# Will this change to a Trainium2 kernel pass its check?

The kernel runs 3 model parts in a row (gte, moonl, ernie) on the 8 cores of one Trainium2 chip. It is written with Tile and Bass and kept as a source tree under src/, which a build step joins into one file. The check builds it, runs it in the instruction-level simulator with the race detector on, and compares the outputs with a reference. The source before the change passes.

## The change

~~~diff
--- a/src/common/exchange.py
+++ b/src/common/exchange.py
@@ -8,4 +8,7 @@
     send(cc, sem, out, mine, "repeat", "R p f -> S p R f")
 def scatter(cc, sem, out, mine):
     send(cc, sem, out, mine, "rearrange", "R p S f -> S p R f")
+def credit(cc, sem):
+    told = cc.remote_sem_update_broadcast(cc.sems[sem])
+    cc.wait_inc(cc.sems[sem], told.ins.remote_sem_inc(), block_collective=True)
 
--- a/src/ernie/load.py
+++ b/src/ernie/load.py
@@ -44,7 +44,8 @@
             else:
                 nc.vector.wait_ge(s.pe[0], i + 1)
                 nc.vector.tensor_copy(p.kt[:, u, :], both[:, 0:1408]).then_inc(s.dve[0], 1)
-        done[(s.pe[0], n)] = whole(*(p.k[u] for u in seqs), c.ident, *a.pair[2:4])
+        done[(s.pe[0], n)] = whole(*(p.k[u] for u in seqs), c.ident, *a.pair[2 : 2 + min(2, n)])
         done[(s.dve[0], (n + 1) // 2)] = whole(p.kt, a.pair[2])
-        done[(s.act[0], n // 2)] = whole(p.kt, a.pair[3])
+        if n > 1:
+            done[(s.act[0], n // 2)] = whole(p.kt, a.pair[3])
 
--- a/src/ernie/mix.py
+++ b/src/ernie/mix.py
@@ -18,6 +18,7 @@
     parts, stat, done = p.z_all[:].rearrange("p (b g) (k i) -> p g b k i", g=2, k=8), a.bank(2)[:, 0:24], {}
     with tc.tile_critical(name="ernie_norm", done=done):
         clock.keep(nc, c, a.bank(3), 4)
+        nc.sync.wait_ge(s.dve[0], 1)
         nc.vector.tensor_tensor(p.z[:].rearrange("p k (b i) -> p b k i", b=4), parts[:, 0], parts[:, 1], OP.add).then_inc(s.dve[0], 1)
         nc.scalar.wait_ge(s.dve[0], 1)
         nc.scalar.activation(p.sq[:], p.z[:], ACT.Square).then_inc(s.act[0], 1)
--- a/src/gte/attend.py
+++ b/src/gte/attend.py
@@ -4,8 +4,8 @@
 from src.gte.config import SCALE, TILE_COL, TILE_ROWS
 from src.gte.project import GROUPS, angles, chunk
 OP, ACT, AX = mybir.AluOpType, mybir.ActivationFunctionType, mybir.AxisListType
-LATE_BANK = (6, 7, 6, 7, 6, 7)
-ORDER = "S0 S1 L0 S2 L1 T0 S3 L2 T1 S4 L3 T2 S5 L4 T3 L5 S6 M0 M1 M2 T4 S7 M3 T5 S8 M4 T6 M5 T7 M6 T8 M7 M8"
+LATE_BANK = (6, 7, 6, 4, 7, 6)
+ORDER = "L0 L1 S0 S1 L3 S2 T0 S3 L2 T1 S4 L4 T2 S5 L5 T3 S6 M0 M1 M2 T4 S7 M3 T5 S8 M4 T6 M5 T7 M6 T8 M7 M8"
 PARTS = ((0, 3, 6, slice(0, 320)), (1, 6, 7, slice(0, 320)), (2, 8, 6, slice(0, 256)), (2, 9, 7, slice(256, 320)))
 def tile_scores(nc, p, a, s, n):
     h, i = n // 3, n % 3
@@ -20,8 +20,8 @@
     last.then_inc(s.pe[0], 1)
 def late_projection(nc, c, p, a, s, n):
     bank = a.bank(LATE_BANK[n])
-    if n >= 2:
-        nc.tensor.wait_ge((s.dve[3], s.dve[3], s.dve[3], s.act[2])[n - 2], (2, 4, 6, 1)[n - 2])
+    if n in (2, 4, 5):
+        nc.tensor.wait_ge(s.dve[3], {2: 2, 4: 4, 5: 6}[n])
     if n < 3:
         chunk(nc, p, bank[:, 0:320], GROUPS[n][1], GROUPS[n][2], 1).then_inc(s.pe[3], 1)
         return
@@ -39,6 +39,8 @@
     rows, out, one = TILE_ROWS[i], turned_tile(a, n), dict(stop=True, skip_group_check=True)
     q = slice(TILE_COL[i], TILE_COL[i] + rows)
     nc.tensor.wait_ge(s.dve[1], n + 1)
+    if n == 0:
+        nc.tensor.wait_ge(s.act[2], 1)
     if n < 7:
         nc.tensor.wait_ge(s.act[0], n)
     for j in range(5):
@@ -103,13 +105,14 @@
     for k in range(1, 4):
         scaled(nc, p, a, s, k)
 def weights(nc, p, a, s):
+    values(nc, p, a, s, 0)
     for n in range(9):
         h, i = n // 3, n % 3
         nc.scalar.wait_ge(s.pe[1], n + 1)
         out = p.pt[h][:, :, TILE_COL[i] : TILE_COL[i] + TILE_ROWS[i]]
         nc.scalar.activation(out, turned_tile(a, n), ACT.Exp, scale=SCALE).then_inc(s.act[0], 1)
-        if n in (1, 2, 3):
-            values(nc, p, a, s, n - 1)
+        if n in (1, 2):
+            values(nc, p, a, s, n)
         for k in ((0,) if n == 4 else (1,) if n == 6 else (2, 3) if n == 8 else ()):
             h, tiles, bank, cols = PARTS[k]
             nc.scalar.wait_ge(s.pe[2], tiles)
@@ -138,7 +141,7 @@
         done[(s.pe[0], 9)] = whole(*p.qz, *p.kt, *a.pair[0:2])
         done[(s.pe[1], 9)] = whole(*p.qz, *p.kt, c.ones, *p.diag, *a.pair[0:3])
         done[(s.pe[2], 9)] = whole(p.va, *p.pt, a.pair[3])
-        done[(s.pe[3], 6)] = whole(p.wk, p.wq, p.wv, p.xt, p.xq, p.bv, a.pair[3])
+        done[(s.pe[3], 6)] = whole(p.wk, p.wq, p.wv, p.xt, p.xq, p.bv, *a.pair[2:4])
         done[(s.dve[0], 9)] = whole(p.negm, *a.pair[0:2])
         done[(s.dve[1], 9)] = whole(c.ident, p.negm, *p.diag)
         done[(s.dve[2], 2)] = whole(p.mix_send[0])
@@ -147,5 +150,5 @@
         done[(s.pool[0], 2)] = whole(p.kt[1], *p.t)
         done[(s.act[0], 9)] = whole(*p.pt, *a.pair[0:3])
         done[(s.act[1], 8)] = whole(*p.rec, a.pair[3])
-        done[(s.act[2], 3)] = whole(p.va, a.pair[3])
+        done[(s.act[2], 3)] = whole(p.va, *a.pair[2:4])
 
--- a/src/gte/project.py
+++ b/src/gte/project.py
@@ -1,6 +1,7 @@
 from concourse import mybir
 from src.common import stream
 from src.common.order import whole
+from src.gte.rows import half
 OP = mybir.AluOpType
 GROUPS = ((0, "k", slice(0, 320)), (2, "k", slice(320, 640)), (4, "q", slice(0, 320)))
 def chunk(nc, p, out, what, cols, m):
@@ -10,8 +11,21 @@
     return last
 def angles(p, what):
     return (p.bcol[:, 3:6], p.cst) if what == "k" else (p.bcol[:, 0:3], p.csq)
+def turn_angles(nc, c, p, a, s, pid):
+    for i in range(2):
+        bank = a.bank_bf(5 + i)[:, 0:640]
+        for t in range(5):
+            last = nc.tensor.transpose(bank[:, 128 * t : 128 * t + 128], p.cs4[:, i, t, :], c.ident[:])
+        last.then_inc(s.pe[2], 1)
+        out = p.cst[:, i : i + 1, :].rearrange("p o (s i) -> p o s i", i=80)
+        nc.scalar.wait_ge(s.pe[2], 1 + i)
+        nc.scalar.copy(out[:, 0, :, 64:80], bank[:, 0:128].rearrange("p (s i) -> p s i", i=16)).then_inc(s.act[0], 1)
+        nc.scalar.copy(out[:, 0, :, 0:64], bank[:, 128:640].rearrange("p (s i) -> p s i", i=64)).then_inc(s.act[0], 1)
+    nc.vector.wait_ge(s.act[0], 4)
+    nc.vector.tensor_copy(p.csq[:].rearrange("p k (s i) -> p k s i", i=40), half(p.cst[:], pid)).then_inc(s.dve[2], 1)
 def turns(nc, p, a, s):
     stt = nc.vector.scalar_tensor_tensor
+    nc.vector.wait_ge(s.dve[2], 2)
     for g, (first, what, cols) in enumerate(GROUPS):
         b, cs = angles(p, what)
         t = p.t[2 * (g % 2) : 2 * (g % 2) + 2]
@@ -34,8 +48,7 @@
     last.then_inc(s.pe[1], 1)
     nc.vector.wait_ge(s.pe[1], 1)
     nc.vector.tensor_copy(p.bcol[:], a.bank(7)[:, 0:6]).then_inc(s.dve[2], 1)
-    nc.vector.wait_ge(s.dve[2], 1)
-def run(tc, nc, c, p, a, s, loads):
+def run(tc, nc, c, p, a, s, pid, loads):
     done = {}
     with tc.tile_critical(name="gte_project", done=done):
         stream.issue(nc, s.load, loads)
@@ -43,15 +56,20 @@
         nc.gpsimd.memset(p.va[:, :, :, 64:128], 1.0).then_inc(s.pool[1], 1)
         for first, what, cols in GROUPS:
             for i, m in enumerate((0, 2)):
+                if first + i == 5:
+                    nc.tensor.wait_ge(s.act[0], 2)
                 chunk(nc, p, a.bank(first + i)[:, 0:320], what, cols, m).then_inc(s.pe[0], 1)
                 if first == i == 0:
                     biases(nc, c, p, a, s)
+                    turn_angles(nc, c, p, a, s, pid)
         turns(nc, p, a, s)
         done[(s.pe[0], 6)] = whole(p.wk, p.wq, p.xt, p.xq, *a.pair[0:3])
         done[(s.dve[0], 4)] = whole(*a.pair[0:2])
-        done[(s.dve[0], 6)] = whole(p.bcol, p.cst, p.csq, a.pair[2])
+        done[(s.dve[0], 6)] = whole(p.cst, p.csq, a.pair[2])
         done[(s.pe[1], 1)] = whole(p.brow, c.ones, a.pair[3])
-        done[(s.dve[2], 1)] = whole(p.bcol, a.pair[3])
+        done[(s.pe[2], 2)] = whole(p.cs4, c.ident, *a.pair[2:4])
+        done[(s.act[0], 4)] = whole(p.cst, *a.pair[2:4])
+        done[(s.dve[2], 2)] = whole(p.bcol, p.csq, a.pair[3])
         done[(s.dve[1], 1)] = whole(p.qz[0])
         done[(s.dve[1], 2)] = whole(p.qz[1], *p.t)
         done[(s.pool[0], 2)] = whole(p.kt[0], *p.t)
--- a/src/gte/rows.py
+++ b/src/gte/rows.py
@@ -12,6 +12,8 @@
 def own_order(t, ap):
     blocks = ap.rearrange("p k (s i) -> p k s i", i=80)
     return blocks[:, :, :, 64:80] if t == 0 else blocks[:, :, 2 * t - 2 : 2 * t, 0:64]
+def half(ap, pid):
+    return ap.rearrange("p k (s i) -> p k s i", i=80)[:, :, :, bass.ds(40 * (pid % 2), 40)]
 def split(t, ap):
     return ap.rearrange("p k (s i) -> p k s i", i=16 if t == 0 else 64)
 def swap_halves(engine, w):
@@ -37,16 +39,6 @@
         else:
             nc.vector.wait_ge(turned, t + 1)
             nc.vector.tensor_copy(out, src).then_inc(s.dve[0], 1)
-    nc.tensor.wait_ge(ready, 5)
-    for i in range(2):
-        bank = a.bank_bf(5 + i)[:, 0:640]
-        for t in range(5):
-            last = nc.tensor.transpose(bank[:, 128 * t : 128 * t + 128], p.cs4[:, i, t, :], c.ident[:])
-        last.then_inc(turned, 1)
-        out = p.cst[:, i : i + 1, :].rearrange("p o (s i) -> p o s i", i=80)
-        nc.scalar.wait_ge(turned, 6 + i)
-        nc.scalar.copy(out[:, 0, :, 64:80], bank[:, 0:128].rearrange("p (s i) -> p s i", i=16)).then_inc(s.act[0], 1)
-        nc.scalar.copy(out[:, 0, :, 0:64], bank[:, 128:640].rearrange("p (s i) -> p s i", i=64)).then_inc(s.act[0], 1)
 def spread_angles(nc, p, s):
     cos, sin = (p.cs4[:, i].rearrange("p t (h two e) -> p t h two e", two=2, e=32) for i in range(2))
     flat = p.cs4[:, 0].rearrange("p t (q e) -> p t q e", e=32)
@@ -71,11 +63,9 @@
     for half, t in ((slice(64, 128), p.qz[0]), (slice(0, 64), p.qz[1]), (slice(64, 128), p.qz[2]), (slice(64, 128), p.kt[1]), (slice(0, 128), p.negm)):
         nc.vector.memset(t[half, :], 0.0).then_inc(s.dve[2], 1)
 def pick(nc, p, s, pid):
-    nc.vector.wait_ge(s.act[0], 6)
+    nc.vector.wait_ge(s.act[0], 2)
     nc.vector.wait_ge(s.dve[0], 3)
-    half = lambda ap: ap.rearrange("p k (s i) -> p k s i", i=80)[:, :, :, bass.ds(40 * (pid % 2), 40)]
-    nc.vector.tensor_copy(p.xq[:].rearrange("p k (s i) -> p k s i", i=40), half(p.xt[:])).then_inc(s.dve[1], 1)
-    nc.vector.tensor_copy(p.csq[:].rearrange("p k (s i) -> p k s i", i=40), half(p.cst[:])).then_inc(s.dve[1], 1)
+    nc.vector.tensor_copy(p.xq[:].rearrange("p k (s i) -> p k s i", i=40), half(p.xt[:], pid)).then_inc(s.dve[1], 1)
 def run(tc, nc, c, p, a, s, ins, pid):
     todo, done = loads(p, ins), {}
     with tc.tile_critical(name="gte_rows", done=done):
@@ -95,12 +85,11 @@
         done[(s.angle[0], 16)] = done[(s.angle[1], 16)] = whole(p.cs)
         done[(s.pool[0], 5)] = whole(c.ones, c.ident, p.cs, p.cs4)
         done[(s.pool[1], 4)] = whole(p.wq)
-        done[(s.pe[0], 7)] = whole(p.rows, c.ident, p.cs4, c.ones, *a.pair)
+        done[(s.pe[0], 5)] = whole(p.rows, c.ident, c.ones, *a.pair)
         done[(s.act[0], 2)] = whole(p.xt, a.pair[1], a.pair[0])
-        done[(s.act[0], 6)] = whole(p.cst, *a.pair[2:4])
         done[(s.dve[0], 3)] = whole(p.xt, *a.pair[0:3])
         done[(s.dve[1], 4)] = whole(p.wk)
         done[(s.dve[1], 8)] = whole(p.brow)
-        done[(s.dve[1], 10)] = whole(p.xq, p.csq)
+        done[(s.dve[1], 9)] = whole(p.xq)
         done[(s.dve[2], 5)] = whole(*p.qz, p.kt[1], p.negm)
 
--- a/src/moonl/attend.py
+++ b/src/moonl/attend.py
@@ -66,10 +66,9 @@
         nc.scalar.activation(out, a.bank(3 + n % 3)[:, 0 : 128 * i + 128], ACT.Exp, scale=SCALE).then_inc(s.act[0], 1)
         if n in (4, 5):
             nc.scalar.wait_ge(s.pe[2], n - 1)
-            inverse(nc, s, p.rec[n - 4][:, 0, :], a.bank(n + 2)[64:128, 256:512], 2 * n - 7)
+            inverse(nc, s, p.rec[0][:, n - 4, :], a.bank(n + 2)[64:128, 256:512], 2 * n - 7)
     nc.scalar.wait_ge(s.pe[2], 8)
-    for h in range(2):
-        inverse(nc, s, p.rec[h][:, 1, :], a.bank(2)[64:128, 256 * h : 256 * h + 256], 2 * h + 5)
+    inverse(nc, s, p.rec[1][:].rearrange("p h q -> p (h q)"), a.bank(2)[64:128], 5)
 def inverse(nc, s, out, total, first):
     nc.scalar.activation(out, total, ACT.Ln).then_inc(s.act[1], 1)
     nc.scalar.wait_ge(s.act[1], first)
@@ -77,10 +76,10 @@
 def scaled(nc, p, a, s):
     for k in range(4):
         h, late = k % 2, k < 2
-        nc.vector.wait_ge(s.act[1], 2 * k + 2)
+        nc.vector.wait_ge(s.act[1], min(2 * k + 2, 6))
         out = p.mix_send[64 * h : 64 * h + 64].rearrange("p s i -> p (s i)")[:, 256 if late else 0 : 512 if late else 256]
         src = a.bank(6 + h)[0:64, 256:512] if late else a.bank(2)[0:64, 256 * h : 256 * h + 256]
-        nc.vector.tensor_tensor(out, src, p.rec[h][:, k // 2, :], OP.mult).then_inc(s.dve[2], 1)
+        nc.vector.tensor_tensor(out, src, p.rec[k // 2][:, h, :], OP.mult).then_inc(s.dve[2], 1)
 def run(tc, nc, c, p, a, s, loads):
     done = {}
     with tc.tile_critical(name="moonl_attend", done=done):
@@ -97,5 +96,5 @@
         done[(s.dve[1], 8)] = whole(c.ident, p.negm, *p.diag)
         done[(s.dve[2], 4)] = whole(p.mix_send, *p.rec, a.pair[1], a.pair[3])
         done[(s.act[0], 8)] = whole(*p.pt, *a.pair[1:3])
-        done[(s.act[1], 8)] = whole(*p.rec, a.pair[1], a.pair[3])
+        done[(s.act[1], 6)] = whole(*p.rec, a.pair[1], a.pair[3])
 
--- a/src/moonl/project.py
+++ b/src/moonl/project.py
@@ -4,7 +4,6 @@
 OP = mybir.AluOpType
 def matmuls(nc, c, p, a, s):
     h, lk = ([t[:].rearrange("p r (k i) -> p r k i", k=3) for t in ts] for ts in (p.h_all, [p.lk_all]))
-    clock.keep(nc, c, a.bank(0), 4)
     for piece in range(2):
         for m in (1, 0):
             for k in range(3 * piece, 3 * piece + 3):
@@ -19,6 +18,7 @@
         for k in range(2):
             last = nc.tensor.matmul(out, lk[0][:, r, k, :], p.lift4[:, k, 128:256], start=r < 2 and k == 0, stop=k == 1, skip_group_check=True)
     last.then_inc(s.pe[0], 1)
+    clock.keep(nc, c, a.bank(7), 8)
 def plain_parts(nc, p, a, s):
     for n, bank, out in ((2, 0, p.qt), (3, 2, p.kt)):
         nc.scalar.wait_ge(s.pe[0], n)
@@ -56,7 +56,8 @@
         matmuls(nc, c, p, a, s)
         plain_parts(nc, p, a, s)
         turned_parts(nc, p, a, s)
-        done[(s.pe[0], 4)] = whole(c.ones, p.wq4, *p.h_all, p.lift4, p.lk_all, *a.pair[0:2])
+        done[(s.pe[0], 4)] = whole(p.wq4, *p.h_all, p.lift4, p.lk_all, *a.pair[0:2])
+        done[(s.pe[0], 4)] += whole(c.ones, a.pair[3])
         done[(s.act[0], 5)] = whole(*p.qt, *p.kt, p.va, *a.pair[0:2])
         done[(s.dve[0], 6)] = whole(*p.qt, *p.kt, *p.t, p.cos, p.sin, p.lk_all, *a.pair[0:2])
 
--- a/src/schedule.py
+++ b/src/schedule.py
@@ -28,14 +28,14 @@
     c, g, m, e = consts.place(a), gte_plan.place(a), moonl_plan.place(a), ernie_plan.place(a)
     y0_dram, y1_dram = nc.dram_tensor("y0_gathered", [8, 80, 768], BF), nc.dram_tensor("y1_gathered", [8, 64, 1024], BF)
     landing = [t[:] for t in (*g.mix, *g.x1_all, *g.y_all, y0_dram, *m.h_all, m.lk_all, m.mix, *m.h2_all, *m.y_all, y1_dram, e.x_all, e.z_all, e.y_all)]
-    with tc.manual_schedule(), exchange.opened(tc, landing, 22) as cc:
+    with tc.manual_schedule(), exchange.opened(tc, landing, 24) as cc:
         program(tc, nc, ins, outs, cc, a, s, c, g, m, e, y0_dram, y1_dram)
 def program(tc, nc, ins, outs, cc, a, s, c, g, m, e, y0_dram, y1_dram):
     pid = nc.vector.partition_id()
     nc.scalar.preload_act_table_set("natural_log_exp_and_others")
     gte_rows.run(tc, nc, c, g, a, s, ins, pid)
     consts.masks(tc, nc, c, s)
-    gte_project.run(tc, nc, c, g, a, s, gte_mix.loads(g, ins) + gte_ffn.loads(g, ins))
+    gte_project.run(tc, nc, c, g, a, s, pid, gte_mix.loads(g, ins) + gte_ffn.loads(g, ins))
     moonl_ffn_loads = moonl_load.ffn_loads(m, ins)
     gte_attend.run(tc, nc, c, g, a, s, moonl_load.loads(m, ins) + ernie_load.angle_loads(e, ins) + consts.loads(c, ins) + moonl_ffn_loads[0:2])
     for i in range(2):
@@ -59,29 +59,32 @@
     exchange.gather(cc, 9, m.lk_all[:], m.lk[:].rearrange("p k i -> p (k i)"))
     gte_finish.rows(tc, nc, c, g, a, s)
     moonl_project.pads(tc, nc, m, s)
-    ernie_load.turn_keys(tc, nc, c, e, a, s, (0, 1))
-    moonl_project.run(tc, nc, c, m, a, s, values[0:2] + ernie_load.weight_loads(e, ins, "qkv"))
+    ernie_load.turn_keys(tc, nc, c, e, a, s, (0,))
+    moonl_project.run(tc, nc, c, m, a, s, values[0:1] + ernie_load.weight_loads(e, ins, "qkv"))
+    exchange.credit(cc, 22)
     exchange.send(cc, 10, y0_dram[:], g.y0_rows[:], "repeat", "R p f -> S R p f")
     moonl_attend.run(tc, nc, c, m, a, s, [])
     exchange.scatter(cc, 11, m.mix[:], m.mix_send[:])
-    ernie_load.turn_keys(tc, nc, c, e, a, s, (2, 3))
-    moonl_mix.run(tc, nc, c, m, a, s, g.y0, values[2:4] + ernie_load.weight_loads(e, ins, ("gate",)))
+    ernie_load.turn_keys(tc, nc, c, e, a, s, (1, 2))
+    moonl_mix.run(tc, nc, c, m, a, s, g.y0, values[1:3] + ernie_load.weight_loads(e, ins, ("gate",)))
     for q in range(2):
         exchange.scatter(cc, 12 + q, m.h2_all[q][:], m.h2_send[q][:])
-    ernie_load.turn_keys(tc, nc, c, e, a, s, (4, 5))
-    moonl_ffn.run(tc, nc, m, a, s, ernie_load.weight_loads(e, ins, "o") + values[4:6])
+    ernie_load.turn_keys(tc, nc, c, e, a, s, (3,))
+    moonl_ffn.run(tc, nc, m, a, s, ernie_load.weight_loads(e, ins, "o") + values[3:4])
     for q in range(4):
         exchange.scatter(cc, 14 + q, m.y_all[q][:], m.y_send[q][:])
     gte_finish.store(nc, y0_dram, outs[0])
+    ernie_load.turn_keys(tc, nc, c, e, a, s, (4, 5))
     moonl_finish.run(tc, nc, c, m, a, s, e.x_send)
     exchange.scatter(cc, 18, e.x_all[:], e.x_send[:])
     moonl_finish.rows(tc, nc, c, m, a, s)
-    ernie_enter.run(tc, nc, c, e, a, s, ernie_load.weight_loads(e, ins, ("up", "down")))
+    ernie_enter.run(tc, nc, c, e, a, s, values[4:6] + ernie_load.weight_loads(e, ins, ("up", "down")))
+    exchange.credit(cc, 23)
+    exchange.send(cc, 19, y1_dram[:], m.y1_rows[:], "repeat", "R p f -> S R p f")
     ernie_attend.run(tc, nc, c, e, a, s)
     ernie_mix.part(tc, nc, c, e, a, s)
     exchange.gather(cc, 20, e.z_all[:], e.z_part[:])
     ernie_mix.normed(tc, nc, c, e, a, s)
-    exchange.send(cc, 19, y1_dram[:], m.y1_rows[:], "repeat", "R p f -> S R p f")
     nc.sync.dma_start(out=outs[1][:].rearrange("(r p) f -> r p f", r=8), in_=y1_dram[:])
     ernie_ffn.run(tc, nc, e, a, s)
     exchange.gather(cc, 21, e.y_all[:], e.y_part[:])
~~~

## Review

The diff reorders ORDER and LATE_BANK in src/gte/attend.py and replaces the waits of late_projection, so the bank reuse there comes first. Which waits does each tile_scores, late_projection and turned tile hold before it writes a bank, and which semaphore does each instruction raise?

~~~text
$ cat -n src/gte/attend.py | sed -n '1,72p'
1	from concourse import mybir
2	from src.common import stream
3	from src.common.order import whole
4	from src.gte.config import SCALE, TILE_COL, TILE_ROWS
5	from src.gte.project import GROUPS, angles, chunk
6	OP, ACT, AX = mybir.AluOpType, mybir.ActivationFunctionType, mybir.AxisListType
7	LATE_BANK = (6, 7, 6, 7, 6, 7)
8	ORDER = "S0 S1 L0 S2 L1 T0 S3 L2 T1 S4 L3 T2 S5 L4 T3 L5 S6 M0 M1 M2 T4 S7 M3 T5 S8 M4 T6 M5 T7 M6 T8 M7 M8"
9	PARTS = ((0, 3, 6, slice(0, 320)), (1, 6, 7, slice(0, 320)), (2, 8, 6, slice(0, 256)), (2, 9, 7, slice(256, 320)))
10	def tile_scores(nc, p, a, s, n):
11	    h, i = n // 3, n % 3
12	    rows, col, out = TILE_ROWS[i], TILE_COL[i], a.pair[n % 2]
13	    if n >= 2:
14	        nc.tensor.wait_ge(s.dve[0], n - 1)
15	    if n == 6:
16	        nc.tensor.wait_ge(s.dve[3], 7)
17	        nc.tensor.wait_ge(s.pool[0], 2)
18	    for lo, hi in ((0, 512), (512, 640)):
19	        last = nc.tensor.matmul(out[0:rows, lo:hi], p.qz[h][:, col : col + rows], p.kt[h // 2][:, lo:hi], start=True, stop=True)
20	    last.then_inc(s.pe[0], 1)
21	def late_projection(nc, c, p, a, s, n):
22	    bank = a.bank(LATE_BANK[n])
23	    if n >= 2:
24	        nc.tensor.wait_ge((s.dve[3], s.dve[3], s.dve[3], s.act[2])[n - 2], (2, 4, 6, 1)[n - 2])
25	    if n < 3:
26	        chunk(nc, p, bank[:, 0:320], GROUPS[n][1], GROUPS[n][2], 1).then_inc(s.pe[3], 1)
27	        return
28	    for j in range(2 * (n - 3), min(5, 2 * (n - 3) + 2)):
29	        out = bank[:, 256 * (j % 2) : 256 * (j % 2) + 192]
30	        for k in range(6):
31	            nc.tensor.matmul(out, p.xt[:, k, 128 * j : 128 * j + 128], p.wv[:, k, :], start=k == j % 2 == 0, stop=False, skip_group_check=True)
32	        last = nc.tensor.matmul(out, c.ones[0:1, :], p.bv[:], start=False, stop=True, skip_group_check=True)
33	    last.then_inc(s.pe[3], 1)
34	def turned_tile(a, n):
35	    rows = TILE_ROWS[n % 3]
36	    return a.pair[(2, 1, 0)[max(0, n - 6)]][:, 0 : 5 * rows].rearrange("p (j q) -> p j q", j=5)
37	def turned_scores(nc, c, p, a, s, n):
38	    h, i = n // 3, n % 3
39	    rows, out, one = TILE_ROWS[i], turned_tile(a, n), dict(stop=True, skip_group_check=True)
40	    q = slice(TILE_COL[i], TILE_COL[i] + rows)
41	    nc.tensor.wait_ge(s.dve[1], n + 1)
42	    if n < 7:
43	        nc.tensor.wait_ge(s.act[0], n)
44	    for j in range(5):
45	        nc.tensor.matmul(out[:, j], p.kt[h // 2][:, 128 * j : 128 * j + 128], p.qz[h][:, q], start=j * rows in (0, 512), **one)
46	    for blocks in ((slice(0, 4), slice(4, 5)) if rows == 128 else (slice(0, 5),)):
47	        shift = p.diag[h][:, q].unsqueeze(1).broadcast_to([128, blocks.stop - blocks.start, rows])
48	        last = nc.tensor.matmul(out[:, blocks], c.ones[:], shift, start=False, **one)
49	    last.then_inc(s.pe[1], 1)
50	def mix(nc, p, a, s, n):
51	    h, i = n // 3, n % 3
52	    q = slice(TILE_COL[i], TILE_COL[i] + TILE_ROWS[i])
53	    if n == 0:
54	        nc.tensor.wait_ge(s.act[2], 3)
55	    if n in (6, 8):
56	        nc.tensor.wait_ge(s.dve[2], n // 2 - 2)
57	    nc.tensor.wait_ge(s.act[0], n + 1)
58	    for j in range(5):
59	        last = nc.tensor.matmul(a.bank(7 if n == 8 else 6 + h % 2)[:, q], p.va[:, j, h, :], p.pt[h][:, j, q], start=j == 0, stop=True, skip_group_check=True)
60	    last.then_inc(s.pe[2], 1)
61	def matmuls(nc, c, p, a, s):
62	    for step in ORDER.split():
63	        n = int(step[1])
64	        if step[0] == "S":
65	            tile_scores(nc, p, a, s, n)
66	        elif step[0] == "L":
67	            late_projection(nc, c, p, a, s, n)
68	        elif step[0] == "T":
69	            turned_scores(nc, c, p, a, s, n)
70	        else:
71	            mix(nc, p, a, s, n)
72	def late_turn(nc, p, a, s, g):
~~~

Lines 23-33 show each late projection raising s.pe[3] once, so the new ORDER counts L3 as 3 and L2 as 4; line 12 puts tile scores in pairs 0 and 1, and line 36 puts T0-T6 in pair 2. Hazard one: counts of s.pe[3] tied to the wrong projection. Hazard two: L3 in bank 4 overwritten by T0. Which counts do the readers late_turn and values wait for?

~~~text
$ cat -n src/gte/attend.py | sed -n '72,151p'
72	def late_turn(nc, p, a, s, g):
73	    stt = nc.vector.scalar_tensor_tensor
74	    _, what, cols = GROUPS[g]
75	    (b, cs), third = angles(p, what), a.bank(LATE_BANK[g])[:, 0:320]
76	    t = p.t[2 * (g % 2) : 2 * (g % 2) + 2]
77	    nc.vector.wait_ge(s.pe[3], g + 1)
78	    if g == 2:
79	        nc.vector.wait_ge(s.pool[0], 1)
80	    stt(t[0][0:64, :], third[0:64], b[0:64, 1:2], cs[0:64, 0, cols], OP.add, OP.mult).then_inc(s.dve[3], 1)
81	    stt(t[1][0:64, :], third[64:128], b[64:128, 1:2], cs[64:128, 1, cols], OP.add, OP.mult).then_inc(s.dve[3], 1)
82	    if what == "k":
83	        nc.gpsimd.wait_ge(s.dve[3], 2 * g + 2)
84	        nc.gpsimd.tensor_tensor(p.kt[1][0:64, cols], t[0][0:64, :], t[1][0:64, :], OP.add).then_inc(s.pool[0], 1)
85	    else:
86	        nc.vector.wait_ge(s.dve[3], 6)
87	        nc.vector.tensor_tensor(p.qz[2][0:64, :], t[0][0:64, :], t[1][0:64, :], OP.add).then_inc(s.dve[3], 1)
88	def maxima(nc, c, p, a, s):
89	    for n in range(10):
90	        if n < 9:
91	            rows = TILE_ROWS[n % 3]
92	            nc.vector.wait_ge(s.pe[0], n + 1)
93	            nc.vector.tensor_reduce(p.negm[0:rows, n : n + 1], a.pair[n % 2][0:rows, 0:640], AX.X, OP.max, negate=True).then_inc(s.dve[0], 1)
94	        if n >= 1:
95	            h, i = (n - 1) // 3, (n - 1) % 3
96	            nc.vector.wait_ge(s.dve[0], n)
97	            out = p.diag[h][:, TILE_COL[i] : TILE_COL[i] + TILE_ROWS[i]]
98	            nc.vector.tensor_scalar(out, c.ident[:, 0 : TILE_ROWS[i]], p.negm[:, n - 1 : n], None, OP.mult).then_inc(s.dve[1], 1)
99	        if 1 <= n <= 3:
100	            late_turn(nc, p, a, s, n - 1)
101	        if n == 8:
102	            scaled(nc, p, a, s, 0)
103	    for k in range(1, 4):
104	        scaled(nc, p, a, s, k)
105	def weights(nc, p, a, s):
106	    for n in range(9):
107	        h, i = n // 3, n % 3
108	        nc.scalar.wait_ge(s.pe[1], n + 1)
109	        out = p.pt[h][:, :, TILE_COL[i] : TILE_COL[i] + TILE_ROWS[i]]
110	        nc.scalar.activation(out, turned_tile(a, n), ACT.Exp, scale=SCALE).then_inc(s.act[0], 1)
111	        if n in (1, 2, 3):
112	            values(nc, p, a, s, n - 1)
113	        for k in ((0,) if n == 4 else (1,) if n == 6 else (2, 3) if n == 8 else ()):
114	            h, tiles, bank, cols = PARTS[k]
115	            nc.scalar.wait_ge(s.pe[2], tiles)
116	            nc.scalar.activation(p.rec[h][:, cols], a.bank(bank)[64:128, cols], ACT.Ln).then_inc(s.act[1], 1)
117	            nc.scalar.wait_ge(s.act[1], 2 * k + 1)
118	            nc.scalar.activation(p.rec[h][:, cols], p.rec[h][:, cols], ACT.Exp, scale=-1.0).then_inc(s.act[1], 1)
119	def values(nc, p, a, s, n):
120	    j = 2 * n
121	    tiles = min(2, 5 - j)
122	    nc.scalar.wait_ge(s.pe[3], n + 4)
123	    src = a.bank(LATE_BANK[n + 3])[:, 0 : 256 * tiles].rearrange("p (j n) -> p j n", j=tiles)[:, :, 0:192].rearrange("p j (h e) -> p j h e", h=3)
124	    nc.scalar.copy(p.va[:, j : j + tiles, :, 0:64], src).then_inc(s.act[2], 1)
125	def scaled(nc, p, a, s, k):
126	    h, _, bank, cols = PARTS[k]
127	    nc.vector.wait_ge(s.act[1], 2 * k + 2)
128	    out = p.mix_send[h // 2][64 * (h % 2) : 64 * (h % 2) + 64].rearrange("p s i -> p (s i)")
129	    nc.vector.tensor_tensor(out[:, cols], a.bank(bank)[0:64, cols], p.rec[h][:, cols], OP.mult).then_inc(s.dve[2], 1)
130	def run(tc, nc, c, p, a, s, loads):
131	    done = {}
132	    with tc.tile_critical(name="gte_attend", done=done):
133	        stream.issue(nc, s.load, loads)
134	        stream.list_done(done, s.load, loads)
135	        matmuls(nc, c, p, a, s)
136	        maxima(nc, c, p, a, s)
137	        weights(nc, p, a, s)
138	        done[(s.pe[0], 9)] = whole(*p.qz, *p.kt, *a.pair[0:2])
139	        done[(s.pe[1], 9)] = whole(*p.qz, *p.kt, c.ones, *p.diag, *a.pair[0:3])
140	        done[(s.pe[2], 9)] = whole(p.va, *p.pt, a.pair[3])
141	        done[(s.pe[3], 6)] = whole(p.wk, p.wq, p.wv, p.xt, p.xq, p.bv, a.pair[3])
142	        done[(s.dve[0], 9)] = whole(p.negm, *a.pair[0:2])
143	        done[(s.dve[1], 9)] = whole(c.ident, p.negm, *p.diag)
144	        done[(s.dve[2], 2)] = whole(p.mix_send[0])
145	        done[(s.dve[2], 4)] = whole(p.mix_send[1], *p.rec, a.pair[3])
146	        done[(s.dve[3], 7)] = whole(p.bcol, p.cst, p.csq, *p.t, p.qz[2], a.pair[3])
147	        done[(s.pool[0], 2)] = whole(p.kt[1], *p.t)
148	        done[(s.act[0], 9)] = whole(*p.pt, *a.pair[0:3])
149	        done[(s.act[1], 8)] = whole(*p.rec, a.pair[3])
150	        done[(s.act[2], 3)] = whole(p.va, a.pair[3])
~~~

Answer: late_turn at line 77 waits for g+1 and values at line 122 for n+4, neither in a hunk, so L3 as third and L2 as fourth increment break both; the new T0 wait for s.act[2] comes ahead of L2. Hazard three: the cycle between T0, values and L2. Hazard four is project.py's moved angles, named in the diff. What orders bcol, cst and banks 5 to 7 there?

~~~text
$ cat -n src/gte/project.py | sed -n '1,60p'
1	from concourse import mybir
2	from src.common import stream
3	from src.common.order import whole
4	OP = mybir.AluOpType
5	GROUPS = ((0, "k", slice(0, 320)), (2, "k", slice(320, 640)), (4, "q", slice(0, 320)))
6	def chunk(nc, p, out, what, cols, m):
7	    w, x = (p.wk, p.xt) if what == "k" else (p.wq, p.xq)
8	    for k in range(6):
9	        last = nc.tensor.matmul(out, w[:, k, 128 * m : 128 * m + 128], x[:, k, cols], start=k == 0, stop=k == 5)
10	    return last
11	def angles(p, what):
12	    return (p.bcol[:, 3:6], p.cst) if what == "k" else (p.bcol[:, 0:3], p.csq)
13	def turns(nc, p, a, s):
14	    stt = nc.vector.scalar_tensor_tensor
15	    for g, (first, what, cols) in enumerate(GROUPS):
16	        b, cs = angles(p, what)
17	        t = p.t[2 * (g % 2) : 2 * (g % 2) + 2]
18	        if g == 2:
19	            nc.vector.wait_ge(s.pool[0], 1)
20	        for i, col in enumerate((0, 2)):
21	            nc.vector.wait_ge(s.pe[0], 2 * g + i + 1)
22	            stt(t[i][:], a.bank(first + i)[:, 0:320], b[:, col : col + 1], cs[:, i, cols], OP.add, OP.mult).then_inc(s.dve[0], 1)
23	        if what == "k":
24	            nc.gpsimd.wait_ge(s.dve[0], 2 * g + 2)
25	            nc.gpsimd.tensor_tensor(p.kt[0][:, cols], t[0][:], t[1][:], OP.add).then_inc(s.pool[0], 1)
26	    nc.vector.wait_ge(s.dve[0], 6)
27	    for h in range(2):
28	        half = slice(64 * h, 64 * h + 64)
29	        nc.vector.tensor_tensor(p.qz[h][half, :], p.t[0][half, :], p.t[1][half, :], OP.add).then_inc(s.dve[1], 1)
30	def biases(nc, c, p, a, s):
31	    for m in range(6):
32	        row = p.brow[:, m // 3, 128 * (m % 3) : 128 * (m % 3) + 128]
33	        last = nc.tensor.matmul(a.bank(7)[:, m : m + 1], row, c.ones[0:1, 0:1], start=m == 0, stop=True, skip_group_check=True)
34	    last.then_inc(s.pe[1], 1)
35	    nc.vector.wait_ge(s.pe[1], 1)
36	    nc.vector.tensor_copy(p.bcol[:], a.bank(7)[:, 0:6]).then_inc(s.dve[2], 1)
37	    nc.vector.wait_ge(s.dve[2], 1)
38	def run(tc, nc, c, p, a, s, loads):
39	    done = {}
40	    with tc.tile_critical(name="gte_project", done=done):
41	        stream.issue(nc, s.load, loads)
42	        stream.list_done(done, s.load, loads)
43	        nc.gpsimd.memset(p.va[:, :, :, 64:128], 1.0).then_inc(s.pool[1], 1)
44	        for first, what, cols in GROUPS:
45	            for i, m in enumerate((0, 2)):
46	                chunk(nc, p, a.bank(first + i)[:, 0:320], what, cols, m).then_inc(s.pe[0], 1)
47	                if first == i == 0:
48	                    biases(nc, c, p, a, s)
49	        turns(nc, p, a, s)
50	        done[(s.pe[0], 6)] = whole(p.wk, p.wq, p.xt, p.xq, *a.pair[0:3])
51	        done[(s.dve[0], 4)] = whole(*a.pair[0:2])
52	        done[(s.dve[0], 6)] = whole(p.bcol, p.cst, p.csq, a.pair[2])
53	        done[(s.pe[1], 1)] = whole(p.brow, c.ones, a.pair[3])
54	        done[(s.dve[2], 1)] = whole(p.bcol, a.pair[3])
55	        done[(s.dve[1], 1)] = whole(p.qz[0])
56	        done[(s.dve[1], 2)] = whole(p.qz[1], *p.t)
57	        done[(s.pool[0], 2)] = whole(p.kt[0], *p.t)
58	        done[(s.pool[1], 1)] = whole(p.va)
~~~

Line 122 of src/gte/attend.py needs s.pe[3] at 4, and the cycle holds only if the count starts this section at zero. Where in the tree is s.pe[3] or s.act[2] raised, waited on or placed, and where is the group s opened or cleared?

~~~text
$ grep -rnE 's\.pe\[3\]|s\.act\[2\]|alloc_sem|semaphore|sem_clear|def tile_critical' src
src/gte/attend.py:24:        nc.tensor.wait_ge((s.dve[3], s.dve[3], s.dve[3], s.act[2])[n - 2], (2, 4, 6, 1)[n - 2])
src/gte/attend.py:26:        chunk(nc, p, bank[:, 0:320], GROUPS[n][1], GROUPS[n][2], 1).then_inc(s.pe[3], 1)
src/gte/attend.py:33:    last.then_inc(s.pe[3], 1)
src/gte/attend.py:54:        nc.tensor.wait_ge(s.act[2], 3)
src/gte/attend.py:77:    nc.vector.wait_ge(s.pe[3], g + 1)
src/gte/attend.py:122:    nc.scalar.wait_ge(s.pe[3], n + 4)
src/gte/attend.py:124:    nc.scalar.copy(p.va[:, j : j + tiles, :, 0:64], src).then_inc(s.act[2], 1)
src/gte/attend.py:141:        done[(s.pe[3], 6)] = whole(p.wk, p.wq, p.wv, p.xt, p.xq, p.bv, a.pair[3])
src/gte/attend.py:150:        done[(s.act[2], 3)] = whole(p.va, a.pair[3])
src/common/sems.py:3:    new = lambda name, n: [tc.alloc_semaphore(f"{name}{i}") for i in range(n)]
~~~

Answer: the grep over src/ listed s.pe[3] and s.act[2] in src/gte/attend.py and nowhere else, and src/common/sems.py line 3 allocates. In project.py, line 36 copies columns of bank 7 into bcol, and the hunk adds waits for the moved angles. Next, gte/rows.py, from which the angles moved: do its remaining waits and done counts match what still raises s.act[0], s.pe[0] and s.dve[1]?

~~~text
$ cat -n src/gte/rows.py | sed -n '18,97p'
18	    out = []
19	    for first, into, heads in ((128, 192, 1), (0, 256, 2)):
20	        src, dst = (w[:, :, s : s + 64 * heads].rearrange("p c (h two e) -> p c h two e", two=2, e=32) for s in (first, into))
21	        out += [engine.tensor_copy(dst[:, :, :, side, :], src[:, :, :, 1 - side, :]) for side in range(2)]
22	    return out
23	def turn(nc, c, p, a, s):
24	    turned, ready = s.pe[0], s.pool[0]
25	    nc.tensor.wait_ge(ready, 2)
26	    clock.keep(nc, c, a.bank(7), 6)
27	    for t in range(5):
28	        nc.tensor.wait_ge(*stream.there(s.load, t))
29	        bank = a.bank_bf(t)[:, 0:768].rearrange("p (k n) -> p k n", k=6)
30	        for k in range(6):
31	            last = nc.tensor.transpose(bank[:, k, :], p.rows[:, t, 128 * k : 128 * k + 128], c.ident[:])
32	        last.then_inc(turned, 1)
33	        out, src = own_order(t, p.xt[:]), split(t, bank)
34	        if t % 2:
35	            nc.scalar.wait_ge(turned, t + 1)
36	            nc.scalar.copy(out, src).then_inc(s.act[0], 1)
37	        else:
38	            nc.vector.wait_ge(turned, t + 1)
39	            nc.vector.tensor_copy(out, src).then_inc(s.dve[0], 1)
40	    nc.tensor.wait_ge(ready, 5)
41	    for i in range(2):
42	        bank = a.bank_bf(5 + i)[:, 0:640]
43	        for t in range(5):
44	            last = nc.tensor.transpose(bank[:, 128 * t : 128 * t + 128], p.cs4[:, i, t, :], c.ident[:])
45	        last.then_inc(turned, 1)
46	        out = p.cst[:, i : i + 1, :].rearrange("p o (s i) -> p o s i", i=80)
47	        nc.scalar.wait_ge(turned, 6 + i)
48	        nc.scalar.copy(out[:, 0, :, 64:80], bank[:, 0:128].rearrange("p (s i) -> p s i", i=16)).then_inc(s.act[0], 1)
49	        nc.scalar.copy(out[:, 0, :, 0:64], bank[:, 128:640].rearrange("p (s i) -> p s i", i=64)).then_inc(s.act[0], 1)
50	def spread_angles(nc, p, s):
51	    cos, sin = (p.cs4[:, i].rearrange("p t (h two e) -> p t h two e", two=2, e=32) for i in range(2))
52	    flat = p.cs4[:, 0].rearrange("p t (q e) -> p t q e", e=32)
53	    nc.gpsimd.wait_ge(s.angle[0], 16)
54	    nc.gpsimd.tensor_copy(flat, p.cs[:, 0].unsqueeze(2).broadcast_to([128, 5, 4, 32])).then_inc(s.pool[0], 1)
55	    nc.gpsimd.wait_ge(s.angle[1], 16)
56	    for side, sign in ((0, -1.0), (1, 1.0)):
57	        src = p.cs[:, 1].unsqueeze(2).broadcast_to([128, 5, 2, 32])
58	        nc.gpsimd.tensor_scalar(sin[:, :, :, side, :], src, sign, None, OP.mult).then_inc(s.pool[0], 1)
59	def pack(nc, p, s):
60	    nc.vector.wait_ge(*stream.there(s.load, WK))
61	    for copy in swap_halves(nc.vector, p.wk[:]):
62	        copy.then_inc(s.dve[1], 1)
63	    nc.vector.wait_ge(*stream.there(s.load, BIAS))
64	    nc.vector.wait_ge(*stream.there(s.load, BIAS + 1))
65	    for copy in swap_halves(nc.vector, p.brow[:]):
66	        copy.then_inc(s.dve[1], 1)
67	    nc.gpsimd.wait_ge(*stream.there(s.load, WQ))
68	    for copy in swap_halves(nc.gpsimd, p.wq[:]):
69	        copy.then_inc(s.pool[1], 1)
70	def pads(nc, p, s):
71	    for half, t in ((slice(64, 128), p.qz[0]), (slice(0, 64), p.qz[1]), (slice(64, 128), p.qz[2]), (slice(64, 128), p.kt[1]), (slice(0, 128), p.negm)):
72	        nc.vector.memset(t[half, :], 0.0).then_inc(s.dve[2], 1)
73	def pick(nc, p, s, pid):
74	    nc.vector.wait_ge(s.act[0], 6)
75	    nc.vector.wait_ge(s.dve[0], 3)
76	    half = lambda ap: ap.rearrange("p k (s i) -> p k s i", i=80)[:, :, :, bass.ds(40 * (pid % 2), 40)]
77	    nc.vector.tensor_copy(p.xq[:].rearrange("p k (s i) -> p k s i", i=40), half(p.xt[:])).then_inc(s.dve[1], 1)
78	    nc.vector.tensor_copy(p.csq[:].rearrange("p k (s i) -> p k s i", i=40), half(p.cst[:])).then_inc(s.dve[1], 1)
79	def run(tc, nc, c, p, a, s, ins, pid):
80	    todo, done = loads(p, ins), {}
81	    with tc.tile_critical(name="gte_rows", done=done):
82	        for i, name in enumerate(("cos", "sin")):
83	            nc.scalar.dma_start(out=p.cs[:, i], in_=ins["gte_" + name][:].rearrange("(t p) e -> p t e", p=128)).then_inc(s.angle[i], 16)
84	        stream.issue(nc, s.load, todo)
85	        nc.gpsimd.memset(c.ones[:], 1.0).then_inc(s.pool[0], 1)
86	        nc.gpsimd.wait_ge(s.pool[0], 1)
87	        pick_diagonal = dict(pattern=[[-1, 128]], base=0, channel_multiplier=1)
88	        nc.gpsimd.affine_select(c.ident[:], c.ones[:], compare_op=OP.is_equal, fill=0.0, **pick_diagonal).then_inc(s.pool[0], 1)
89	        pads(nc, p, s)
90	        spread_angles(nc, p, s)
91	        turn(nc, c, p, a, s)
92	        pack(nc, p, s)
93	        pick(nc, p, s, pid)
94	        stream.list_done(done, s.load, todo)
95	        done[(s.angle[0], 16)] = done[(s.angle[1], 16)] = whole(p.cs)
96	        done[(s.pool[0], 5)] = whole(c.ones, c.ident, p.cs, p.cs4)
97	        done[(s.pool[1], 4)] = whole(p.wq)
~~~

The diff calls cc.remote_sem_update_broadcast, cc.wait_inc and opened with 24, and the sems group starts in src/common/sems.py; a build refusal there would come ahead of any wait. Which lines in the libraries define these calls and tile_critical, with their checks on done?

~~~text
$ grep -rnE 'def tile_critical|def remote_sem_update_broadcast|def wait_inc|def remote_sem_inc|deadlock|def wait_ge|done\b.*(raise|assert)|(raise|assert).*done\b' lib/concourse
(library or docs, not printed)
~~~

Answer: rows.py lines 74-78 show pick waiting for six s.act[0] increments, four from the moved copies, so the hunk's two match line 36; pool[0] at 5 covers p.cs4. The grep pointed to lib/concourse/tile_rust.pyi line 849 for tile_critical. How do done counts and semaphores carry from one section to the next, and what is refused?

~~~text
$ cat -n lib/concourse/tile_rust.pyi | sed -n '849,915p'
(library or docs, not printed)
~~~

The signature in lib/concourse/tile_rust.pyi takes a done mapping and says nothing of carried counts or refusals; that stays open. The cycle needs s.pe[3] and s.act[2] to start at zero, and no refusal ahead of it. What do the pages on Tile say about a critical section's done counts, semaphores and refusals?

~~~text
$ grep -rnE 'tile_critical|done=|critical section' docs
(library or docs, not printed)
~~~

The grep showed docs/trainium-docs/programming-models/02-tile.md lines 135-160: values under done= count from the entry of their section, so s.pe[3] and s.act[2], both listed, start gte_attend at zero; one case in which the drains stay, with a warning, is a done= that omits a tensor written in the section or placed by alloc_sbuf_tensor_at. The hunks drop p.bcol from one done entry and change several others. What in the full rules would be refused or left unordered at a section's edge?

~~~text
$ cat -n docs/trainium-docs/programming-models/02-tile.md | sed -n '145,172p'
(library or docs, not printed)
~~~

The page showed that Tile stops a compile when it is able to count that a body falls short of its largest listed value; rows.py keeps 5 increments of s.pe[0] and 2 scalar copies, matching the hunk. Hazard five: p.cs4 now lives into gte_project, beside p.t, p.va and its loads, where bytes could be shared. Where does the tree place cs4 and its neighbours?

~~~text
$ grep -rnE 'cs4|\bcst\b.*=|csq.*=|rec\b.*=|alloc_sbuf_tensor_at|def place|at\(|\bt = |va\b.*=.*(sb|place|at|new)' src/gte/plan.py
3:def place(a):
5:    p.wq = a.at("w0", 0, "gte_wq", [128, 6, 384])
6:    p.wk = a.at("w0", 4608, "gte_wk", [128, 6, 384])
7:    p.wv = a.at("w0", 9216, "gte_wv", [128, 6, 192])
8:    p.wo_a = a.at("w0", 11520, "gte_wo_a", [128, 4, 768])
9:    p.wo_b = a.at("w0", 17664, "gte_wo_b", [64, 4, 768])
10:    p.gate = a.at("w0", 23808, "gte_gate", [128, 6, 768])
11:    p.up = a.at("w0", 33024, "gte_up", [128, 6, 768])
12:    p.down = a.at("w0", 42240, "gte_down", [128, 6, 768])
13:    p.rows = a.at("kv", 0, "gte_rows", [128, 5, 768])
14:    p.cs = a.at("kv", 7680, "gte_cs", [128, 2, 5, 32])
15:    p.cs4 = a.at("kv", 8320, "gte_cs4", [128, 2, 5, 128])
16:    p.xt = a.at("kv", 10880, "gte_xt", [128, 6, 640])
17:    p.xq = a.at("kv", 18560, "gte_xq", [128, 6, 320])
18:    p.cst = a.at("kv", 22400, "gte_cst", [128, 2, 640])
19:    p.csq = a.at("kv", 24960, "gte_csq", [128, 2, 320])
20:    p.kt = [a.at("kv", 26240 + 1280 * i, f"gte_kt{i}", [128, 640]) for i in range(2)]
21:    p.va = a.at("kv", 28800, "gte_va", [128, 5, 3, 128])
22:    p.brow = a.at("kv", 32640, "gte_brow", [1, 2, 384])
23:    p.bv = a.at("kv", 34176, "gte_bv", [1, 192])
24:    p.bcol = a.at("kv", 34560, "gte_bcol", [128, 6], F32)
25:    p.xown = a.at("kv", 34592, "gte_xown", [128, 6, 80])
26:    p.pt = [a.at("act", 3200 * i, f"gte_pt{i}", [128, 5, 320]) for i in range(3)]
27:    p.rec = [a.at("act", 9600 + 1280 * h, f"gte_rec{h}", [64, 320], F32) for h in range(3)]
28:    p.diag = [a.at("act", 13440 + 640 * i, f"gte_diag{i}", [128, 320]) for i in range(3)]
29:    p.negm = a.at("act", 15360, "gte_negm", [128, 16], F32)
30:    p.qz = [a.at("act", 15424 + 640 * h, f"gte_qz{h}", [128, 320]) for h in range(3)]
31:    p.mix_send = [a.at("act", 17344, "gte_mix_send0", [128, 8, 40]), a.at("act", 17984, "gte_mix_send1", [64, 8, 40])]
32:    p.t = [a.at("act", 18624 + 1280 * i, f"gte_t{i}", [128, 320], F32) for i in range(4)]
33:    p.mix = [a.at("rx", 17408, "gte_mix0", [128, 8, 40]), a.at("rx", 18048, "gte_mix1", [64, 8, 40])]
34:    p.zb = a.at("act", 23744, "gte_zb", [128, 6, 80])
35:    p.c = a.at("act", 24704, "gte_c", [128, 6, 80], F32)
36:    p.sq = a.at("act", 26624, "gte_sq", [128, 6, 80])
37:    p.r = a.at("act", 27584, "gte_r", [128, 80], F32)
38:    p.n = a.at("act", 27904, "gte_n", [128, 6, 80], F32)
39:    p.x1 = a.at("act", 29824, "gte_x1", [128, 6, 80])
40:    p.x1_send = [a.at("act", 30784 + 1920 * q, f"gte_x1_send{q}", [128, 8, 120]) for q in range(2)]
41:    p.y0 = a.at("act", 34624, "gte_y0", [128, 6, 80])
42:    p.y0_rows = a.at("act", 35584, "gte_y0_rows", [80, 768])
43:    p.x1_all = [a.at("rx", 1920 * q, f"gte_x1_all{q}", [128, 8, 120]) for q in range(2)]
(44 lines in all)
~~~

The lines put cs4 at kv 8320 with 2*5*128 two-byte values, ending at 10880 where gte_xt starts, clear of gte_t and gte_va; that closes hazard five among gte tiles. Hazard six: the build could refuse exchange.credit before a run. Where are its two library calls defined, and what do those definitions take?

~~~text
$ grep -rnE 'def (remote_sem_update_broadcast|remote_sem_inc|wait_inc)|remote_sem_update_broadcast\(|block_collective: bool' lib/concourse
(library or docs, not printed)
~~~

lib/concourse/tile.py lines 727-734 and 1256 define wait_inc with block_collective and the broadcast, and mybir.pyi 1175 remote_sem_inc, so no missing name there; whether the sends are refused stays open. Project.py now imports half from rows.py, where a cycle of imports or a clashing name could stop the build. Which modules import either file, and who else binds half?

~~~text
$ grep -rnE 'src\.gte\.(project|rows)|src\.gte import|def half|\bhalf =|for half' src
src/main.py:3:from src.gte import config as gte
src/gte/project.py:28:        half = slice(64 * h, 64 * h + 64)
src/gte/rows.py:71:    for half, t in ((slice(64, 128), p.qz[0]), (slice(0, 64), p.qz[1]), (slice(64, 128), p.qz[2]), (slice(64, 128), p.kt[1]), (slice(0, 128), p.negm)):
src/gte/rows.py:76:    half = lambda ap: ap.rearrange("p k (s i) -> p k s i", i=80)[:, :, :, bass.ds(40 * (pid % 2), 40)]
src/gte/attend.py:5:from src.gte.project import GROUPS, angles, chunk
src/moonl/project.py:35:        half = slice(32 * head, 32 * head + 32)
src/moonl/finish.py:12:                half = slice(32 * (r % 2), 32 * (r % 2) + 32)
src/schedule.py:10:from src.gte import attend as gte_attend
src/schedule.py:11:from src.gte import ffn as gte_ffn
src/schedule.py:12:from src.gte import finish as gte_finish
src/schedule.py:13:from src.gte import mix as gte_mix
src/schedule.py:14:from src.gte import plan as gte_plan
src/schedule.py:15:from src.gte import project as gte_project
src/schedule.py:16:from src.gte import rows as gte_rows
~~~

The grep over src/ showed no import of gte/project from rows.py, so no import cycle; the bindings of half it lists, besides the lambda the diff removes, are local slices. The placement of consts and how exchange.credit lowers were not read and stay open. Does the check stop at the cycle between T0, values and L2, or at something ahead of it?

## Verdict

1. The change: ORDER in src/gte/attend.py becomes "L0 L1 S0 S1 L3 S2 T0 S3 L2 ...", L3 moves to bank 4, and turned_scores waits for s.act[2] at 1 when n is 0.
2. Before: L0 to L5 raised s.pe[3] in index order (lines 26, 33), matching the waits g+1 (line 77) and n+4 (line 122). No hunk changes those waits.
3. Now L3 is the third increment and L2 the fourth. values(0), first on the scalar queue of that section's weights, still waits for s.pe[3] at 4, which needs L2. Its copy (line 124) alone can raise s.act[2] to 1. T0 waits for that on the tensor engine and stands ahead of L2. The count stays at 3: L0, L1, L3. A grep over src/ put both semaphores in this file alone, and both are listed in done, whose values count from the section's entry. Tensor and scalar wait on each other for ever.
4. Also wrong: late_turn(2) waits for 3, met by L3, and could read bank 6 before L2. It follows S3, behind T0, so it is not reached.
5. gte_project: bank 5 is guarded by s.act[0] at 2, csq by s.act[0] at 4, turns by s.dve[2] at 2; cs4 ends at 10880, where xt begins. Closed by the hunk and plan.py lines 15-16.
6. Open: consts placement, credit's lowering, the moonl and ernie hunks. Weighed as less likely to stop it first.

Forecast: deadlock.

## The check

~~~text
tile_stack_gte_moonl_ernie.py: 35 modules, 1656 lines
E   concourse.bass_interp.DeadlockException: Deadlock detected!
Core 3 deadlocked waiting for Sem104 (pe3), sem=3 is_ge 4 in I-3955
Core 3 deadlocked waiting for Sem107 (act2), sem=0 is_ge 1 in I-606
Core 3 deadlocked waiting for Sem101 (pe0), sem=14 is_ge 15 in I-809
Core 3 deadlocked waiting for Sem111 (dve2), sem=7 is_ge 9 in I-3962
Core 3 deadlocked waiting for Sem102 (pe1), sem=1 is_ge 11 in I-4029
(cores stuck: [0, 1, 2, 3, 4, 5, 6, 7]; every core's waits and its program are in check.log)
1 failed
~~~

## Finding the cause

The check stopped at a deadlock on all 8 cores: s.pe[3] stands at 3 and one instruction waits for 4, while another waits for s.act[2] at 1, as lines 122 and the new T0 wait read. src/ernie/load.py, changed too, comes next. With odd group sizes, do turn_keys' waits and increments still reach the done counts the diff lists?

~~~text
$ cat -n src/ernie/load.py | sed -n '1,54p'
1	from concourse import mybir
2	from src.common import stream
3	from src.common.order import whole
4	OP = mybir.AluOpType
5	def angle_loads(p, ins):
6	    return [(p.cs, p.cs[i : i + 1, :], ins["ernie_" + n][:]) for i, n in enumerate(("cos", "sin"))]
7	def key_loads(p, ins):
8	    return [(p.k[u], p.k[u][:], ins["ernie_k_past"][u, 0].rearrange("(p j) e -> p j e", p=128)) for u in range(6)]
9	def value_loads(p, ins):
10	    return [(p.v, p.v[:, u], ins["ernie_v_past"][u, 0].rearrange("(p j) e -> p j e", p=128)) for u in range(6)]
11	def weight_loads(p, ins, names):
12	    by_name = dict(q=p.wq, k=p.wk, v=p.wv, o=p.wo, gate=p.gate, up=p.up, down=p.down)
13	    return [stream.whole_weight(by_name[n], ins["ernie_w_" + n]) for n in names]
14	def build_turn(tc, nc, c, p, a, s):
15	    bank, done = a.bank_bf(7), {}
16	    with tc.tile_critical(name="ernie_turn", done=done):
17	        pairs = p.cs2[:].rearrange("p (i two) -> p i two", two=2)
18	        for side in range(2):
19	            last = nc.vector.tensor_copy(pairs[:, :, side], p.cs[:])
20	        last.then_inc(s.dve[0], 1)
21	        nc.tensor.wait_ge(s.dve[0], 1)
22	        nc.tensor.transpose(bank[:, 0:2], p.cs2[:], c.ident[0:2, 0:2]).then_inc(s.pe[0], 1)
23	        nc.vector.wait_ge(s.pe[0], 1)
24	        nc.vector.tensor_copy(p.cols[:], bank[:, 0:2]).then_inc(s.dve[0], 1)
25	        nc.vector.wait_ge(s.dve[0], 2)
26	        nc.vector.tensor_scalar(p.turn_a[:], c.swap_signed[:], p.cols[:, 1:2], None, OP.mult).then_inc(s.dve[0], 1)
27	        nc.vector.wait_ge(s.dve[0], 3)
28	        nc.vector.scalar_tensor_tensor(c.turn[:], c.ident[:], p.cols[:, 0:1], p.turn_a[:], OP.mult, OP.add).then_inc(s.dve[0], 1)
29	        done[(s.pe[0], 1)] = whole(p.cs2, c.ident, a.pair[3])
30	        done[(s.dve[0], 4)] = whole(p.cs, p.cs2, p.cols, p.turn_a, c.swap_signed, c.ident, c.turn, a.pair[3])
31	def turn_keys(tc, nc, c, p, a, s, seqs):
32	    done, n = {}, len(seqs)
33	    with tc.tile_critical(name="ernie_keys", done=done):
34	        for i, u in enumerate(seqs):
35	            both = a.pair[2 + i % 2][:].bitcast(p.kt.dtype)
36	            if i >= 2:
37	                nc.tensor.wait_ge((s.dve[0], s.act[0])[i % 2], i // 2)
38	            for j in range(11):
39	                last = nc.tensor.transpose(both[:, 128 * j : 128 * j + 128], p.k[u][:, j, :], c.ident[:])
40	            last.then_inc(s.pe[0], 1)
41	            if i % 2:
42	                nc.scalar.wait_ge(s.pe[0], i + 1)
43	                nc.scalar.copy(p.kt[:, u, :], both[:, 0:1408]).then_inc(s.act[0], 1)
44	            else:
45	                nc.vector.wait_ge(s.pe[0], i + 1)
46	                nc.vector.tensor_copy(p.kt[:, u, :], both[:, 0:1408]).then_inc(s.dve[0], 1)
47	        done[(s.pe[0], n)] = whole(*(p.k[u] for u in seqs), c.ident, *a.pair[2 : 2 + min(2, n)])
48	        done[(s.dve[0], (n + 1) // 2)] = whole(p.kt, a.pair[2])
49	        if n > 1:
50	            done[(s.act[0], n // 2)] = whole(p.kt, a.pair[3])
~~~

Lines 36-50 give one key set one s.pe[0] and one s.dve[0] increment and pass over s.act[0], as the diff's counts say; that closes the odd groups. The diff also loads values[0:1] after key set 0 alone, where earlier two went together. Where does src/ernie/plan.py place k, v and kt?

~~~text
$ grep -rnE 'p\.(k|v|kt|cs|cs2|x_send) = ' src/ernie/plan.py
12:    p.v = a.at("kv", 0, "ernie_v", [128, 6, 11, 128])
13:    p.kt = a.at("kv", 16896, "ernie_kt", [128, 6, 1408])
14:    p.k = [a.at("kv", 2816 * u, f"ernie_k{u}", [128, 11, 128]) for u in range(6)]
15:    p.x_send = a.at("act", 28416, "ernie_x_send", [128, 8, 48])
42:    p.cs = a.at("const", 2720, "ernie_cs", [2, 64])
43:    p.cs2 = a.at("const", 2848, "ernie_cs2", [2, 128])
~~~

Lines 12-14 of src/ernie/plan.py give each k[u] 11*128*2 = 2816 bytes at 2816*u, the bytes of v[:, u], so a value load follows the turn of its own key. The patch sets the s.pe[3] counts to the new order. Does the whole kernel then pass, or does another part of the change fail?

The message has s.pe[3] at 3 against a wait for 4, and s.act[2] at 0 against a wait for 1. The changed ORDER in src/gte/attend.py puts L0, L1 and L3 ahead of T0, and L2 behind it. In values, line 122 of the old source still asks n + 4, so values(0) waits for the fourth increment, which L2 now makes. The added wait in turned_scores keeps T0, ahead of L2 on the tensor engine, until values(0) raises s.act[2]. Neither can go on. The changed ORDER with the added wait set this off. With L0, L1, L3, L2, L4, L5 as increments 1 to 6, values needs 3, 5, 6. The old late_turn count g + 1 is wrong for the same reason: its counts become 1, 2, 4, since L3 would satisfy 3 for L2.

~~~diff
--- a/src/gte/attend.py
+++ b/src/gte/attend.py
@@ -76,7 +76,7 @@
     _, what, cols = GROUPS[g]
     (b, cs), third = angles(p, what), a.bank(LATE_BANK[g])[:, 0:320]
     t = p.t[2 * (g % 2) : 2 * (g % 2) + 2]
-    nc.vector.wait_ge(s.pe[3], g + 1)
+    nc.vector.wait_ge(s.pe[3], (1, 2, 4)[g])
     if g == 2:
         nc.vector.wait_ge(s.pool[0], 1)
     stt(t[0][0:64, :], third[0:64], b[0:64, 1:2], cs[0:64, 0, cols], OP.add, OP.mult).then_inc(s.dve[3], 1)
@@ -122,7 +122,7 @@
 def values(nc, p, a, s, n):
     j = 2 * n
     tiles = min(2, 5 - j)
-    nc.scalar.wait_ge(s.pe[3], n + 4)
+    nc.scalar.wait_ge(s.pe[3], (3, 5, 6)[n])
     src = a.bank(LATE_BANK[n + 3])[:, 0 : 256 * tiles].rearrange("p (j n) -> p j n", j=tiles)[:, :, 0:192].rearrange("p j (h e) -> p j h e", h=3)
     nc.scalar.copy(p.va[:, j : j + tiles, :, 0:64], src).then_inc(s.act[2], 1)
 def scaled(nc, p, a, s, k):
~~~

The run should get past gte_attend: values(0) goes on after L3, T0 follows, and late_turn(2) reads bank 6 after L2. The check likely passes. The part least known is exchange.credit and the earlier send of y1.

~~~text
tile_stack_gte_moonl_ernie.py: 35 modules, 1656 lines
Relative error of output 0 in the simulator: 3.588e-03
Relative error of output 1 in the simulator: 6.526e-03
Relative error of output 2 in the simulator: 8.407e-03
1 passed
~~~

The fix was run again with one part left out at a time (lines of the changed kernel):
- src/gte/attend.py:79: needed; without it: E   concourse.bass_interp.WorkerRaceCondition: Worker process crashed during simulation: 1 (exit code 1), 2 (exit code 1), 3 (exit code 1), 4 (exit code 1), 5 (exit code 1), 6 (exit code 1), 7 (exit c
- src/gte/attend.py:125: needed; without it: E   concourse.bass_interp.DeadlockException: Deadlock detected!

## Why

In src/gte/attend.py the new ORDER makes L3 the third s.pe[3] increment and L2 the fourth, but values(0) still waited for 4. T0, ahead of L2 on the tensor engine, newly waited for s.act[2] at 1, which values(0) raises, so neither could go on. The changed kernel's run shows s.pe[3] at 3 against 4 and s.act[2] at 0 against 1. With values at 3, 5, 6 and late_turn at 1, 2, 4 the check passed; without the values edit it deadlocked. Without the late_turn edit it ended in WorkerRaceCondition; the printed text names no tile, so a read of bank 6 ahead of L2 is only likely there. In gte_attend, what held was each s.pe[3] wait equal to its projection's place among the L steps of ORDER; what failed was reordered steps with the old counts.

Read before the verdict: src/gte/attend.py:1-72, src/gte/attend.py:72-151, src/gte/project.py:1-60, src/gte/rows.py:18-97, lib/concourse/tile_rust.pyi:849-915, docs/trainium-docs/programming-models/02-tile.md:145-172.
